# Will this change to a Trainium2 kernel pass its check?

The kernel runs 3 model parts in a row (gpt2xl, stablelm, starcoder3) on the 8 cores of one Trainium2 chip. It is written with Tile and Bass and kept as a source tree under src/, which a build step joins into one file. The check builds it, runs it in the instruction-level simulator with the race detector on, and compares the outputs with a reference. The source before the change passes.

## The change

~~~diff
--- a/src/gpt2xl/head24.py
+++ b/src/gpt2xl/head24.py
@@ -39,9 +39,10 @@
     p = cx.arena.tile("p24", [96, 768], BF16)
     sums, low = (cx.arena.tile("small", [96, 1], F32, i) for i in (7, 8))
     softmax.exponentials(cx, p, sums, s, 1.0, low)
+    yield from pause(2)
     nc.vector.reciprocal(sums, sums)
     nc.vector.tensor_scalar_mul(p, p, sums)
-    yield from pause(3)
+    yield
     pt = cx.arena.tile("pt24", [96, 8, 96], BF16)
     turned = cx.arena.bank("tr", [96, 8, 96], BF16)
     for r in range(8):
--- a/src/schedule.py
+++ b/src/schedule.py
@@ -57,10 +57,10 @@
         st.y0 = {j: cx.ex.boxes[f"y0_{j}"] if j < 2 else gathered[j - 2] for j in range(6)}
         st.y0T = cx.arena.tile("y0T", [128, 13, 96], BF16)
         weave(mlp_up.chunk(cx, st, "A"), (ln2.chunk(cx, st, "B"), 2))
-        plan2.down_loads(cx, st2)
         run_stages(mlp_down.tile(cx, st, "A", 0), mlp_down.tile(cx, st, "A", 1), mlp_up.local(cx, st, "B"))
         weave(mlp_up.chunk(cx, st, "B"), mlp_down.finish(cx, st, "A", (0, 1)))
-        plan3.query_loads(cx, st3, after=st.y0[1])
+        plan2.down_loads(cx, st2, after=st.y0[1])
+        plan3.query_loads(cx, st3)
         plan3.value_loads(cx, st3)
         cx.ex.open(tiles(cx, BOXES2), plan2.PUSHES + plan3.EARLY_PUSHES)
         run_stages(norm2.run(cx, st2, st.y0), gate_up.run(cx, st2))
@@ -68,6 +68,7 @@
         qkv3.rotation(cx, st3)
         cache.start(cx, st3)
         run_stages(down2.run(cx, st2, ("spec16", "spec8")), cache.run(cx, st3))
+        down2.scatter(cx, st2)
         plan3.o_loads(cx, st3, after=cx.ex.boxes["spec8"])
         cx.ex.open(tiles(cx, BOXES3) | {"y0_rest": gathered[:], "y1_gathered": gathered1[:]}, plan.LATE_PUSHES + plan2.LATE_PUSHES + plan3.PUSHES)
         third_layer(cx, st, st2, st3)
@@ -90,17 +91,17 @@
     ln2.start(cx, st)
     mlp_up.start(cx, st)
     weave(attention.tiles(cx, st, c), chain(head24.attend(cx, st), oproj.chunk(cx, st, "A")))
-    norm = ln2.chunk(cx, st, "A")
+    norm, project = ln2.chunk(cx, st, "A"), oproj.chunk(cx, st, "B")
     steps(norm, 3)
-    weave(norm, oproj.chunk(cx, st, "B"))
-    run_stages(mlp_up.local(cx, st, "A"))
+    steps(project, 1)
+    run_stages(norm, project, mlp_up.local(cx, st, "A"))
 def third_layer(cx, st, st2, st3):
     weave(norm3.run(cx, st3, st.y0[0]), mlp_down.tile(cx, st, "B", 2))
-    run_stages(qkv3.run(cx, st3))
-    run_stages(norm3.residual(cx, st3), output2.run(cx, st2, st.rows["A"]), mlp_down.tile(cx, st, "B", 3))
-    weave(chain(scores.queries(cx, st3), scores.new_keys(cx, st3), scores.run(cx, st3)), chain(mlp_down.tile(cx, st, "B", 4), mlp_down.tile(cx, st, "B", 5)))
-    weave(mix.run(cx, st3), mlp_down.finish(cx, st, "B", (2, 3)))
-    run_stages(mlp_down.finish(cx, st, "B", (4, 5)))
+    run_stages(norm3.residual(cx, st3), qkv3.run(cx, st3))
+    run_stages(output2.run(cx, st2, st.rows["A"]), mlp_down.tile(cx, st, "B", 3))
+    attend = chain(scores.queries(cx, st3), scores.new_keys(cx, st3), scores.run(cx, st3), mix.run(cx, st3))
+    weave(attend, chain(mlp_down.tile(cx, st, "B", 4), mlp_down.tile(cx, st, "B", 5)))
+    run_stages(mlp_down.finish(cx, st, "B", (2, 3)), mlp_down.finish(cx, st, "B", (4, 5)))
     run_stages(mix.columns(cx, st3), oproj3.run(cx, st3))
 def tiles(cx, boxes):
     return {n: cx.arena.tile("box_" + n, s, *(t or [BF16])) for n, (s, _, _, *t) in boxes.items()}
--- a/src/stablelm/down.py
+++ b/src/stablelm/down.py
@@ -2,11 +2,13 @@
 from src.common.context import BF16
 from src.stablelm.config import D, DOWN_CUT, KT_HID
 def run(cx, st, boxes):
-    for j in (0, 1):
-        part = down.new_part(cx, D)
+    st.part = [down.new_part(cx, D), down.new_part(cx, D)]
+    for j, part in enumerate(st.part):
         yield from down.partial_rows(cx, part, lambda k, r: st.hid[:r, k, 128 * j : 128 * j + 128], KT_HID, st.wdn, D, DOWN_CUT)
         if j == 0:
             for name, rows in zip(boxes, (slice(1, 33, 2), slice(33, 49, 2))):
                 cx.ex.gather_rows(cx.ex.boxes[name], part[rows, :])
+def scatter(cx, st):
+    for j, part in enumerate(st.part):
         cx.ex.scatter_rows(cx.ex.boxes[f"d2_{j}"], part)
 
--- a/src/stablelm/plan.py
+++ b/src/stablelm/plan.py
@@ -27,6 +27,6 @@
         cx.stream.load(t, pieces, after=after, short=True)
         st.parts.append(t)
         st.wgu += [t[:, k] for k in range(hi - lo)]
-def down_loads(cx, st):
-    st.wdn = Weights(cx, "wdn2", [D], [((), cx.ins["stablelm_w_down"][:, :])], FF_OWN, (3,), pad=False)
+def down_loads(cx, st, after):
+    st.wdn = Weights(cx, "wdn2", [D], [((), cx.ins["stablelm_w_down"][:, :])], FF_OWN, (3,), pad=False, after=after)
 
--- a/src/starcoder3/plan.py
+++ b/src/starcoder3/plan.py
@@ -25,8 +25,8 @@
     v = {k[11:]: a for k, a in cx.ins.items() if k.startswith("starcoder3_")}
     return [("g3", [(0, 0, v["g_a"])]), ("b3", [(0, 0, v["b_a"])]), ("bq3", [(0, 0, v["b_q"])]), ("bkv3", [(0, 0, v["b_k"]), (0, 32, v["b_v"])]),
             *((n, [(0, 0, v[n][0]), (1, 0, v[n][0])]) for n in ("cos", "sin"))]
-def query_loads(cx, st, after):
-    st.wq = Weights(cx, "wq3", [OWN_COLS], [((), cx.ins["starcoder3_w_q"][:, :])], D, (12,), after=after)
+def query_loads(cx, st):
+    st.wq = Weights(cx, "wq3", [OWN_COLS], [((), cx.ins["starcoder3_w_q"][:, :])], D, (12,))
 def key_value_loads(cx, st, after):
     ins = cx.ins
     st.wkv = Weights(cx, "wkv3", [2, 32], [((i,), ins["starcoder3_" + n][:, :]) for i, n in enumerate(("w_k", "w_v"))], D, after=after)
~~~

## Review

The diff moves plan2.down_loads, takes after= from plan3.query_loads, splits down2.scatter out of down2.run in src/stablelm/down.py, replaces the weave of ln2 chunk A and oproj chunk B by run_stages, and regroups third_layer. What is the full order of loads, opens and stages around these hunks?

~~~text
$ cat -n src/schedule.py | sed -n '1,80p'
1	from contextlib import ExitStack
2	from types import SimpleNamespace
3	from src.common.arena import Arena, Region, dtype_bytes
4	from src.common.consts import Consts, Vectors
5	from src.common.context import BF16, Context
6	from src.common.exchange import Exchange
7	from src.common.stream import Stream
8	from src.common.weave import by_hand, chain, run as run_stages, steps, weave
9	from src.gpt2xl import attention, head24, ln1, ln2, mlp_down, mlp_up, oproj, plan, qkv
10	from src.gpt2xl.config import D, STEPS
11	from src.stablelm import down as down2, gate_up, norm as norm2, output as output2, plan as plan2
12	from src.stablelm.config import D as D2
13	from src.starcoder3 import cache, mix, norm as norm3, oproj as oproj3, plan as plan3, qkv as qkv3, scores
14	PHASES = ["ln1", "qkv", "attn", "ob", "dn", "mlpB", "l2n", "l2a", "l2b", "l3a", "l3b", "l3c"]
15	RINGS = {"acc": [(0, 1), (1, 1)], "tr": [(2, 1)], "mix": [(3, 1)], "wide": [(4, 2), (6, 2)], "half": [(4, 1), (6, 1)],
16	         "quad": [(4, 1), (5, 1), (6, 1), (7, 1)], "odd": [(5, 1), (7, 1)], "triple": [(4, 3)], "pair": [(0, 2)]}
17	BOXES2 = plan2.BOXES | plan3.EARLY_BOXES
18	BOXES3 = plan.LATE_BOXES | plan3.BOXES
19	ALL_BOXES = plan.BOXES | plan.MIDDLE_BOXES | BOXES2 | BOXES3
20	COMMON = [
21	    Region("ones", 256, "ln1", "l3c"), Region("ident", 256, "ln1", "l3c"), Region("causal", 256, "ln1", "attn"),
22	    Region("stack16", 32, "ln1", "l3c"), Region("stack8", 32, "ln1", "l3c"), *(Region(f"vec{i}", 256, "ln1", "l3c") for i in range(4)), *(Region(f"vec{i}_rows", 128, "ln1", "qkv") for i in range(4)),
23	    *(Region("ln_" + n, b, "ln1", "mlpB", 4) for n, b in (("stats", 128), ("mv", 8), ("bits", 4), ("var", 4), ("low", 4))),
24	]
25	def run(tc, ins, outs):
26	    cx = Context(tc, ins, outs)
27	    cx.core, cx.parts, cx.lows = tc.nc.partition_id(), 0, 0
28	    with ExitStack() as stack:
29	        boxes = [Region("box_" + n, shape_bytes(s, *t), a, b) for n, (s, a, b, *t) in ALL_BOXES.items()]
30	        cx.arena = Arena(tc, stack, COMMON + plan.REGIONS + plan2.REGIONS + plan3.REGIONS + boxes, PHASES, RINGS)
31	        cx.stream = Stream(cx)
32	        layers(cx)
33	def layers(cx):
34	    nc = cx.nc
35	    st, st2, st3 = SimpleNamespace(x={}, x2={}, hid={}, sums={}, mix={}, rows={}), SimpleNamespace(wgu=[], parts=[]), SimpleNamespace()
36	    ln1.load(cx, st, ("own",), ("sync", "scalar"))
37	    ln1.load(cx, st, (0, 1))
38	    cx.consts, cx.vec = Consts(cx), Vectors()
39	    vectors = [cx.vec.load(cx, "vec0", plan.early_vectors(cx), "scalar")]
40	    plan.small_loads(cx, st)
41	    plan.qkv_loads(cx, st)
42	    ln1.load(cx, st, (2, 3, 4, 5))
43	    plan.last_head_loads(cx, st)
44	    plan.o_loads(cx, st)
45	    plan.up_loads(cx, st)
46	    ln1.start(cx, st)
47	    cx.ex = Exchange(cx)
48	    cx.ex.open(tiles(cx, plan.BOXES), plan.PUSHES)
49	    qkv.start(cx, st)
50	    oproj.start(cx, st)
51	    head24.start(cx, st)
52	    with by_hand(cx):
53	        first_half(cx, st, st2, st3, vectors)
54	        gathered = nc.dram_tensor("y0_gathered", [4, 128, D], BF16)
55	        gathered1 = nc.dram_tensor("y1_gathered", [2, 128, D2], BF16)
56	        cx.ex.open(tiles(cx, plan.MIDDLE_BOXES), plan.MIDDLE_PUSHES)
57	        st.y0 = {j: cx.ex.boxes[f"y0_{j}"] if j < 2 else gathered[j - 2] for j in range(6)}
58	        st.y0T = cx.arena.tile("y0T", [128, 13, 96], BF16)
59	        weave(mlp_up.chunk(cx, st, "A"), (ln2.chunk(cx, st, "B"), 2))
60	        plan2.down_loads(cx, st2)
61	        run_stages(mlp_down.tile(cx, st, "A", 0), mlp_down.tile(cx, st, "A", 1), mlp_up.local(cx, st, "B"))
62	        weave(mlp_up.chunk(cx, st, "B"), mlp_down.finish(cx, st, "A", (0, 1)))
63	        plan3.query_loads(cx, st3, after=st.y0[1])
64	        plan3.value_loads(cx, st3)
65	        cx.ex.open(tiles(cx, BOXES2), plan2.PUSHES + plan3.EARLY_PUSHES)
66	        run_stages(norm2.run(cx, st2, st.y0), gate_up.run(cx, st2))
67	        plan3.key_loads(cx, st3)
68	        qkv3.rotation(cx, st3)
69	        cache.start(cx, st3)
70	        run_stages(down2.run(cx, st2, ("spec16", "spec8")), cache.run(cx, st3))
71	        plan3.o_loads(cx, st3, after=cx.ex.boxes["spec8"])
72	        cx.ex.open(tiles(cx, BOXES3) | {"y0_rest": gathered[:], "y1_gathered": gathered1[:]}, plan.LATE_PUSHES + plan2.LATE_PUSHES + plan3.PUSHES)
73	        third_layer(cx, st, st2, st3)
74	    cx.ex.close()
75	def first_half(cx, st, st2, st3, vectors):
76	    a, b, c = STEPS
77	    ln1.statistics(cx, st)
78	    vectors += [cx.vec.load(cx, f"vec{i + 1}", v(cx)) for i, v in enumerate((plan.late_vectors, plan2.vectors, plan3.vectors))]
79	    cx.vec.turn(cx, vectors[0])
80	    run_stages(ln1.normalize(cx, st, a), ln1.columns(cx, st, a, "quad"), qkv.third_head(cx, st))
~~~

The first schedule.py hunk moves wdn2 to just before wq3 and wq3 loses after=st.y0[1], lines 60 to 64; run_stages and weave are imported from src/common/weave.py at line 8. What regions, phases and box tables does src/starcoder3/plan.py declare for wq3, and what follows query_loads there?

~~~text
$ cat -n src/starcoder3/plan.py | sed -n '1,60p'
1	from src.common.arena import Region
2	from src.common.context import BF16
3	from src.common.stream import Weights
4	from src.starcoder3.config import BLOCKS, D, HEAD, KEYS, OWN_COLS, PAIRS, TOKENS, Y1
5	EIGHT = ("core_a", "core_b", "hbm")
6	SHARDS = {"starcoder3_" + n: s for n, s in {
7	    "w_q": (None, EIGHT), "b_q": (EIGHT,), "w_k": (None, EIGHT), "b_k": (EIGHT,), "w_v": (None, EIGHT), "b_v": (EIGHT,),
8	    "k_past": (EIGHT, None, None, None), "v_past": (EIGHT, None, None, None), "w_o": (None, EIGHT), "b_o": (EIGHT,)}.items()}
9	REGIONS = [
10	    Region("wq3", 24 * OWN_COLS * 2, "mlpB", "l3a"), Region("wkv3", 24 * 64 * 2, "attn", "l3a"), Region("wo3", 24 * OWN_COLS * 2, "l3a", "l3c"),
11	    Region("kn", BLOCKS * 128 * 2, "l2b", "l3a", 6), Region("kT3", PAIRS * KEYS * 2, "l2b", "l3b"), Region("v3", BLOCKS * 128 * 2, "mlpB", "l3c", PAIRS),
12	    Region("rot", 256, "l2b", "l3b"), Region("sgn", 4, "l2b", "l3a"), Region("bo3", OWN_COLS * 2, "mlpB", "l3b"),
13	    Region("x3T", 768, "l3a", "l3b"), Region("h3T", 1152, "l3a", "l3a"), Region("x3r", D * 2, "l3b", "l3b"), Region("x3o", OWN_COLS * 4, "l3b", "l3c"),
14	    *(Region("ln3" + n, size, "l3a", "l3a") for n, size in (("_c", 1536), ("_sq", 768), ("_t", 1536), ("_mean", 96), ("_rstd", 96), ("_bits", 96))),
15	    Region("q3T", 3 * TOKENS * 2, "l3a", "l3a"), Region("kv3T", TOKENS * 2, "l3a", "l3a"), Region("q3r", 448 * 2, "l3a", "l3b"),
16	    Region("qp", PAIRS * 32 * 2, "l3b", "l3b"), Region("kn3", PAIRS * 2, "l3b", "l3b"),
17	    Region("p3", KEYS * 2, "l3b", "l3c", 2), Region("pt3", BLOCKS * 128 * 2, "l3c", "l3c", 2), Region("ptl", 256, "l3c", "l3c", 2),
18	    Region("mix3", 144, "l3c", "l3c"), Region("mix3r", OWN_COLS * 2, "l3c", "l3c"), Region("m3T", 24 * TOKENS * 2, "l3c", "l3c"), Region("y2o", OWN_COLS * 2, "l3c", "l3c"), Region("y2c", 144, "l3c", "l3c", 2),
19	]
20	EARLY_BOXES = {"spec16": ([128, Y1], "l2n", "l3a"), "spec8": ([64, Y1], "l2n", "l3a")}
21	BOXES = {"q3": ([24, OWN_COLS], "l3a", "l3b"), "kv3": ([1, 3, 2, 8, 32], "l3a", "l3c"), "m3": ([24, 8, OWN_COLS], "l3a", "l3c"),
22	         "y2": ([24, 8, OWN_COLS], "l3a", "l3c")}
23	EARLY_PUSHES, PUSHES = 2, 2 + 1 + 1
24	def vectors(cx):
25	    v = {k[11:]: a for k, a in cx.ins.items() if k.startswith("starcoder3_")}
26	    return [("g3", [(0, 0, v["g_a"])]), ("b3", [(0, 0, v["b_a"])]), ("bq3", [(0, 0, v["b_q"])]), ("bkv3", [(0, 0, v["b_k"]), (0, 32, v["b_v"])]),
27	            *((n, [(0, 0, v[n][0]), (1, 0, v[n][0])]) for n in ("cos", "sin"))]
28	def query_loads(cx, st, after):
29	    st.wq = Weights(cx, "wq3", [OWN_COLS], [((), cx.ins["starcoder3_w_q"][:, :])], D, (12,), after=after)
30	def key_value_loads(cx, st, after):
31	    ins = cx.ins
32	    st.wkv = Weights(cx, "wkv3", [2, 32], [((i,), ins["starcoder3_" + n][:, :]) for i, n in enumerate(("w_k", "w_v"))], D, after=after)
33	def cache_pieces(dst, cache, i):
34	    src = cache[i // 2, i % 2].rearrange("(p b) e -> p b e", b=BLOCKS)
35	    return [(dst[:, a:b], src[:, a:b]) for a, b in ((0, 4), (4, 8), (8, 11))]
36	def key_loads(cx, st):
37	    st.kn = [cx.arena.tile("kn", [128, BLOCKS, HEAD], BF16, i) for i in range(PAIRS)]
38	    for i, k in enumerate(st.kn):
39	        cx.stream.load(k, cache_pieces(k, cx.ins["starcoder3_k_past"], i))
40	def value_loads(cx, st):
41	    st.v = [cx.arena.tile("v3", [128, BLOCKS, HEAD], BF16, i) for i in range(PAIRS)]
42	    for i in range(PAIRS):
43	        cx.stream.load(st.v[i], cache_pieces(st.v[i], cx.ins["starcoder3_v_past"], i))
44	    st.bo = cx.arena.tile("bo3", [TOKENS, OWN_COLS], BF16)
45	    cx.stream.load(st.bo, [(st.bo, cx.ins["starcoder3_b_o"][:].partition_broadcast(TOKENS))])
46	def o_loads(cx, st, after):
47	    st.wo = Weights(cx, "wo3", [OWN_COLS], [((), cx.ins["starcoder3_w_o"][:, :])], D, (12,), after=after)
~~~

wq3 lives mlpB to l3a, x3r is declared l3b to l3b and x3o l3b to l3c, while h3T, q3T and ln3 regions live only in l3a; the diff puts norm3.residual ahead of qkv3.run. How does src/common/arena.py, imported by this file, place regions?

~~~text
$ cat -n src/common/arena.py | sed -n '1,75p'
1	import random
2	from dataclasses import dataclass
3	PARTITION_BYTES = 212_480
4	BANK_BYTES = 2048
5	@dataclass(frozen=True)
6	class Region:
7	    name: str
8	    bytes: int
9	    first: str
10	    last: str
11	    slots: int = 1
12	    @property
13	    def span(self):
14	        return -(-self.bytes // 32) * 32 * self.slots
15	def place(regions, live, rank):
16	    placed, offsets, top = [], {}, 0
17	    for r in sorted(regions, key=rank):
18	        a, b = live[r.name]
19	        at = 0
20	        for lo, hi, first, last in placed:
21	            if first <= b and a <= last and lo < at + r.span:
22	                at = max(at, hi)
23	        offsets[r.name] = at
24	        top = max(top, at + r.span)
25	        placed.append((at, at + r.span, a, b))
26	        placed.sort()
27	    return offsets, top
28	def fit(regions, phases, tries=400):
29	    live = {r.name: (phases.index(r.first), phases.index(r.last)) for r in regions}
30	    best = None
31	    for seed in range(tries):
32	        shake = random.Random(seed)
33	        weight = {r.name: r.span * (1 + (seed > 0) * shake.uniform(-0.6, 0.6)) for r in regions}
34	        offsets, top = place(regions, live, lambda r: (-weight[r.name], r.name))
35	        if best is None or top < best[1]:
36	            best = offsets, top
37	        if top <= PARTITION_BYTES:
38	            return best
39	    raise AssertionError(f"SBUF plan needs {best[1]} bytes per partition")
40	class Arena:
41	    def __init__(self, tc, stack, regions, phases, rings):
42	        self.regions = {r.name: r for r in regions}
43	        self.offsets, self.top = fit(regions, phases)
44	        self.sbuf = stack.enter_context(tc.sbuf_pool(name="arena", bufs=1))
45	        self.psum = stack.enter_context(tc.psum_pool(name="banks", bufs=1))
46	        self.rings, self.turn, self.made = rings, dict.fromkeys(rings, 0), 0
47	    def tile(self, name, shape, dtype, slot=0, at=0):
48	        r = self.regions[name]
49	        size = dtype_bytes(dtype)
50	        for n in shape[1:]:
51	            size *= n
52	        assert at + size <= r.bytes and slot < r.slots, (name, shape, at + size, r.bytes)
53	        self.made += 1
54	        where = self.offsets[name] + slot * (r.span // r.slots) + at
55	        return self.sbuf.tile(list(shape), dtype, offset=where, name=f"{name}_{self.made}", tag=f"{name}_{self.made}")
56	    def bank(self, ring, shape, dtype):
57	        runs = self.rings[ring]
58	        first, count = runs[self.turn[ring] % len(runs)]
59	        self.turn[ring] += 1
60	        size = dtype_bytes(dtype)
61	        for n in shape[1:]:
62	            size *= n
63	        assert size <= count * BANK_BYTES, (ring, shape)
64	        self.made += 1
65	        return self.psum.tile(list(shape), dtype, offset=first * BANK_BYTES, name=f"{ring}_{self.made}", tag=f"{ring}_{self.made}")
66	def dtype_bytes(dtype):
67	    return 4 if "32" in str(dtype) else 2
~~~

The function place in arena.py lets two regions share bytes when their phase spans do not meet, lines 20 to 22, and Arena.tile passes the fixed offset to sbuf.tile at line 55; what happens to uses left of an older tile is not shown there. What tiles does norm3.residual take, and which l3a tiles does norm3.run leave alive, in src/starcoder3/norm.py?

~~~text
$ cat -n src/starcoder3/norm.py | sed -n '1,60p'
1	from src.common import down, evac, mm, norms
2	from src.common.context import ALU, BF16, F32
3	from src.stablelm.config import COLUMNS, y0_columns
4	from src.starcoder3.config import D, EPS, KT, OWN_COLS, TOKENS, Y1
5	def run(cx, st, y0):
6	    nc, c = cx.nc, cx.consts
7	    x = cx.arena.bank("acc", [128, 16, TOKENS], F32)
8	    residual = lambda m: [(y0[0:48, col : col + n], c.ident[0:48, 1:48:2], slice(base, base + n)) for col, n, base in y0_columns(m)]
9	    boxes = [(cx.ex.boxes["spec16"], 0), (cx.ex.boxes["spec8"], 16)]
10	    down.sum_in_columns(cx, x, residual, boxes, [c.stack16, c.stack8], COLUMNS)
11	    st.x = cx.arena.tile("x3T", [128, 16, TOKENS], BF16)
12	    evac.copy(cx, st.x, x, act=False)
13	    yield
14	    st.h = cx.arena.tile("h3T", [128, 24, TOKENS], BF16)
15	    work = cx.arena.tile("ln3_c", [128, 16, TOKENS], F32)
16	    yield from norms.columns(cx, st.h, st.x, work, KT, D, EPS, cx.vec("g3", 0, 24), cx.vec("b3", 0, 24), "ln3")
17	def residual(cx, st):
18	    nc = cx.nc
19	    turned = cx.arena.bank("wide", [TOKENS, Y1], BF16)
20	    for m, col, n in COLUMNS:
21	        mm.transpose(cx, turned[:, col : col + n], st.x[:, m, :])
22	    rows = cx.arena.tile("x3r", [TOKENS, D], BF16)
23	    evac.copy(cx, rows[:, :Y1], turned)
24	    evac.copy(cx, rows[:, Y1:], turned[:, : D - Y1])
25	    st.xo = cx.arena.tile("x3o", [TOKENS, OWN_COLS], F32)
26	    nc.vector.tensor_tensor(st.xo, rows[:, cx.own(0, OWN_COLS, OWN_COLS)], st.bo, ALU.add)
27	    yield
~~~

norm3.residual takes x3r and x3o at lines 22 and 25 and reads x3T; norm3.run leaves h3T and x3T. The diff runs residual ahead of qkv3.run, in one run_stages. Which l3a regions does src/starcoder3/qkv.py still read or allocate after its first yield?

~~~text
$ cat -n src/starcoder3/qkv.py | sed -n '1,50p'
1	from src.common import evac, mm
2	from src.common.context import ALU, BF16, F32
3	from src.starcoder3.config import HEAD, OWN_COLS, TOKENS
4	def rotation(cx, st):
5	    nc, ident = cx.nc, cx.consts.ident
6	    sgn = cx.arena.tile("sgn", [128, 1], F32)
7	    nc.vector.tensor_copy(sgn, cx.vec("sin"))
8	    nc.vector.tensor_scalar_mul(sgn[64:128], sgn[64:128], -1.0)
9	    st.rot = cx.arena.tile("rot", [128, 128], BF16)
10	    nc.vector.tensor_scalar_mul(st.rot, ident, cx.vec("cos"))
11	    for a, b in ((slice(0, 64), slice(64, 128)), (slice(64, 128), slice(0, 64))):
12	        nc.vector.scalar_tensor_tensor(st.rot[:, a], ident[:, b], sgn, st.rot[:, a], ALU.mult, ALU.add)
13	def run(cx, st):
14	    acc = cx.arena.bank("mix", [128, 4, TOKENS], F32)
15	    qT = cx.arena.tile("q3T", [128, 3, TOKENS], BF16)
16	    kvT = cx.arena.tile("kv3T", [64, TOKENS], BF16)
17	    for h in range(3):
18	        mm.accumulate(cx, acc[:, h], [(st.wq[k][:, HEAD * h : HEAD * h + HEAD], st.h[:, k, :]) for k in range(24)])
19	        evac.shift(cx, qT[:, h], acc[:, h], cx.vec("bq3", h))
20	        yield
21	    mm.accumulate(cx, acc[0:64, 3], [(st.wkv[k].rearrange("p i c -> p (i c)"), st.h[:, k, :]) for k in range(24)])
22	    evac.shift(cx, kvT, acc[0:64, 3], cx.vec("bkv3")[0:64])
23	    yield
24	    turned = cx.arena.bank("acc", [TOKENS, 448], F32)
25	    for h in range(3):
26	        cx.nc.tensor.matmul(turned[:, HEAD * h : HEAD * h + HEAD], qT[:, h], st.rot, start=True, stop=True)
27	    cx.nc.tensor.matmul(turned[:, OWN_COLS:], kvT, cx.consts.ident[0:64, 0:64], start=True, stop=True)
28	    rows = cx.arena.tile("q3r", [TOKENS, 448], BF16)
29	    evac.copy(cx, rows, turned)
30	    cx.ex.scatter_rows(cx.ex.boxes["q3"], rows[:, :OWN_COLS])
31	    cx.ex.push(cx.ex.boxes["kv3"], rows[:, OWN_COLS:], "R (S t u) (i c) -> S u t i R c", "rearrange", S=8, t=3, u=1, i=2, c=32)
32	    yield
~~~

qkv3.run reads h3T, wq3 and wkv3 at lines 18 and 21 and allocates l3a tiles q3T and kv3T at lines 15 and 16, so the new order takes x3r (l3b) before or amid them. From arena.py lines 15 to 39: which regions and boxes with which bytes and phases compete for x3r's and x3o's place?

~~~text
$ grep -rnE 'Region\(|BOXES[0-9]* = |^ +"[a-z0-9_{}]+": \(\[|^(D|TOKENS|OWN_COLS|BLOCKS|PAIRS|KEYS|Y1|FF|FF_OWN|KT|KT_HID|D_OWN|ROWS|[A-Z_]+(, [A-Z_0-9]+)+) = ' src
src/starcoder3/config.py:1:TOKENS, D, OWN_COLS, Y1 = 24, 3072, 384, 2048
src/starcoder3/config.py:2:SEQS, PAST, HEAD, GROUP = 3, 1408, 128, 12
src/starcoder3/config.py:3:KEYS = PAST + 1
src/starcoder3/config.py:4:BLOCKS = PAST // 128
src/starcoder3/config.py:5:PAIRS = 2 * SEQS
src/starcoder3/config.py:6:EPS, SCALE = 1e-5, 0.088388348
src/starcoder3/config.py:7:KT = [(k % 16, 128) for k in range(24)]
src/starcoder3/plan.py:10:    Region("wq3", 24 * OWN_COLS * 2, "mlpB", "l3a"), Region("wkv3", 24 * 64 * 2, "attn", "l3a"), Region("wo3", 24 * OWN_COLS * 2, "l3a", "l3c"),
src/starcoder3/plan.py:11:    Region("kn", BLOCKS * 128 * 2, "l2b", "l3a", 6), Region("kT3", PAIRS * KEYS * 2, "l2b", "l3b"), Region("v3", BLOCKS * 128 * 2, "mlpB", "l3c", PAIRS),
src/starcoder3/plan.py:12:    Region("rot", 256, "l2b", "l3b"), Region("sgn", 4, "l2b", "l3a"), Region("bo3", OWN_COLS * 2, "mlpB", "l3b"),
src/starcoder3/plan.py:13:    Region("x3T", 768, "l3a", "l3b"), Region("h3T", 1152, "l3a", "l3a"), Region("x3r", D * 2, "l3b", "l3b"), Region("x3o", OWN_COLS * 4, "l3b", "l3c"),
src/starcoder3/plan.py:14:    *(Region("ln3" + n, size, "l3a", "l3a") for n, size in (("_c", 1536), ("_sq", 768), ("_t", 1536), ("_mean", 96), ("_rstd", 96), ("_bits", 96))),
src/starcoder3/plan.py:15:    Region("q3T", 3 * TOKENS * 2, "l3a", "l3a"), Region("kv3T", TOKENS * 2, "l3a", "l3a"), Region("q3r", 448 * 2, "l3a", "l3b"),
src/starcoder3/plan.py:16:    Region("qp", PAIRS * 32 * 2, "l3b", "l3b"), Region("kn3", PAIRS * 2, "l3b", "l3b"),
src/starcoder3/plan.py:17:    Region("p3", KEYS * 2, "l3b", "l3c", 2), Region("pt3", BLOCKS * 128 * 2, "l3c", "l3c", 2), Region("ptl", 256, "l3c", "l3c", 2),
src/starcoder3/plan.py:18:    Region("mix3", 144, "l3c", "l3c"), Region("mix3r", OWN_COLS * 2, "l3c", "l3c"), Region("m3T", 24 * TOKENS * 2, "l3c", "l3c"), Region("y2o", OWN_COLS * 2, "l3c", "l3c"), Region("y2c", 144, "l3c", "l3c", 2),
src/starcoder3/plan.py:20:EARLY_BOXES = {"spec16": ([128, Y1], "l2n", "l3a"), "spec8": ([64, Y1], "l2n", "l3a")}
src/starcoder3/plan.py:21:BOXES = {"q3": ([24, OWN_COLS], "l3a", "l3b"), "kv3": ([1, 3, 2, 8, 32], "l3a", "l3c"), "m3": ([24, 8, OWN_COLS], "l3a", "l3c"),
src/starcoder3/plan.py:22:         "y2": ([24, 8, OWN_COLS], "l3a", "l3c")}
src/starcoder3/plan.py:23:EARLY_PUSHES, PUSHES = 2, 2 + 1 + 1
src/schedule.py:17:BOXES2 = plan2.BOXES | plan3.EARLY_BOXES
src/schedule.py:18:BOXES3 = plan.LATE_BOXES | plan3.BOXES
src/schedule.py:19:ALL_BOXES = plan.BOXES | plan.MIDDLE_BOXES | BOXES2 | BOXES3
src/schedule.py:21:    Region("ones", 256, "ln1", "l3c"), Region("ident", 256, "ln1", "l3c"), Region("causal", 256, "ln1", "attn"),
src/schedule.py:22:    Region("stack16", 32, "ln1", "l3c"), Region("stack8", 32, "ln1", "l3c"), *(Region(f"vec{i}", 256, "ln1", "l3c") for i in range(4)), *(Region(f"vec{i}_rows", 128, "ln1", "qkv") for i in range(4)),
src/schedule.py:23:    *(Region("ln_" + n, b, "ln1", "mlpB", 4) for n, b in (("stats", 128), ("mv", 8), ("bits", 4), ("var", 4), ("low", 4))),
src/schedule.py:29:        boxes = [Region("box_" + n, shape_bytes(s, *t), a, b) for n, (s, a, b, *t) in ALL_BOXES.items()]
src/common/context.py:3:ACT, ALU, AX = mybir.ActivationFunctionType, mybir.AluOpType, mybir.AxisListType
src/gpt2xl/config.py:2:TOKENS, D, HEAD, FF = 768, 1600, 64, 6400
src/gpt2xl/config.py:3:HEADS_OWN, OWN = 3, 16
src/gpt2xl/config.py:6:FF_OWN, FF_LOCAL = 768, 256
src/gpt2xl/config.py:11:KT = ktiles(D)
src/gpt2xl/plan.py:8:    Region("x", 3200, "ln1", "qkv", 5), Region("n", 3200, "ln1", "qkv", 3), Region("xo", 3200, "ln1", "qkv"), Region("no", 3200, "ln1", "qkv"),
src/gpt2xl/plan.py:9:    Region("hT", 19968, "ln1", "qkv"), Region("hTo", 2496, "ln1", "qkv"), Region("xbT", 4992, "ln1", "attn"),
src/gpt2xl/plan.py:10:    Region("w3", 14976, "ln1", "qkv"), Region("w2", 3328, "ln1", "qkv"), Region("w24", 4992, "ln1", "qkv"), Region("wo", 41600, "ln1", "attn"),
src/gpt2xl/plan.py:11:    Region("wup", 19968, "ln1", "mlpB"), Region("wupL", 6656, "ln1", "dn"),
src/gpt2xl/plan.py:12:    Region("wdn", 19200, "attn", "l3c"), Region("wdnL", 6400, "attn", "l3c"),
src/gpt2xl/plan.py:13:    Region("qk", 1536, "ln1", "attn", 5), Region("v", 2304, "ln1", "attn"),
src/gpt2xl/plan.py:14:    Region("p", 1536, "qkv", "attn", 3), Region("pt", 1536, "qkv", "attn", 2), Region("mixr", 384, "qkv", "attn", 2),
src/gpt2xl/plan.py:15:    Region("small", 32, "ln1", "l3c", 9),
(65 lines in all)
~~~

The list gives x3r 6144 bytes (3072 columns of bf16), x3o 1536, h3T 1152, wq3 18432, wkv3 3072, but it stops inside src/gpt2xl/plan.py, so placement is not yet computable. What are the other regions, boxes and push counts there from line 8, including the small, p24 and pt24 tiles of the head24 hunk?

~~~text
$ cat -n src/gpt2xl/plan.py | sed -n '1,48p'
1	import numpy as np
2	from src.common.arena import Region
3	from src.common.context import BF16, F32
4	from src.common.stream import Weights
5	from src.gpt2xl.config import CHUNKS, D, FF_LOCAL, FF_OWN, LAST_HEAD, QKV, own_span, span
6	LN2_PHASES = {"A": ("attn", "attn"), "B": ("ob", "ob")}
7	REGIONS = [
8	    Region("x", 3200, "ln1", "qkv", 5), Region("n", 3200, "ln1", "qkv", 3), Region("xo", 3200, "ln1", "qkv"), Region("no", 3200, "ln1", "qkv"),
9	    Region("hT", 19968, "ln1", "qkv"), Region("hTo", 2496, "ln1", "qkv"), Region("xbT", 4992, "ln1", "attn"),
10	    Region("w3", 14976, "ln1", "qkv"), Region("w2", 3328, "ln1", "qkv"), Region("w24", 4992, "ln1", "qkv"), Region("wo", 41600, "ln1", "attn"),
11	    Region("wup", 19968, "ln1", "mlpB"), Region("wupL", 6656, "ln1", "dn"),
12	    Region("wdn", 19200, "attn", "l3c"), Region("wdnL", 6400, "attn", "l3c"),
13	    Region("qk", 1536, "ln1", "attn", 5), Region("v", 2304, "ln1", "attn"),
14	    Region("p", 1536, "qkv", "attn", 3), Region("pt", 1536, "qkv", "attn", 2), Region("mixr", 384, "qkv", "attn", 2),
15	    Region("small", 32, "ln1", "l3c", 9),
16	    Region("p24", 1536, "attn", "attn"), Region("pt24", 1536, "attn", "attn"),
17	    Region("kvr", 256, "qkv", "attn"), Region("q24", 192, "ln1", "attn"), Region("k24", 1536, "ln1", "attn"),
18	    Region("mask24", 1536, "ln1", "attn"), Region("keys24", 3072, "ln1", "ln1"), Region("tok24", 4, "ln1", "ln1"),
19	    Region("mixT", 2496, "ln1", "attn"), Region("h2o", 2496, "attn", "dn"),
20	    Region("hidA", 3072, "ob", "dn"), Region("hidB", 6144, "mlpB", "l3c"), Region("hidL", 384, "attn", "l3c"),
21	    Region("part", 4096, "dn", "l3c", 2), Region("xd", 4992, "attn", "l3c"),
22	    Region("y0T", 2496, "dn", "l3c"), Region("y0r", 3200, "dn", "l3c"), Region("y0rB", 3200, "l3b", "l3c", 2),
23	    Region("bv", 384, "ln1", "qkv"), Region("bkv", 256, "ln1", "qkv"),
24	    Region("ln2A_x", 4 * 13 * 32, "attn", "attn"), Region("ln2B_x", 4 * 13 * 64, "attn", "ob"),
25	    *(Region("ln2" + c + s, n * own_span(c)[1] * 13, *LN2_PHASES[c]) for c in CHUNKS for s, n in (("_t", 4), ("_sq", 2))),
26	    *(Region("ln2" + c + s, 4 * own_span(c)[1], *LN2_PHASES[c]) for c in CHUNKS for s in ("_mean", "_rstd", "_bits")),
27	]
28	BOXES = {"stats1": ([128, 6, 2], "ln1", "qkv", F32), "kv24": ([96, 8, 128], "ln1", "attn"), "mix": ([128, 8, QKV], "ln1", "attn"), "h2A": ([128, 8, 13, 32], "ln1", "ob")}
29	MIDDLE_BOXES = {"stats2": ([128, 2, 2], "ob", "l2n", F32), "h2B": ([128, 8, 13, 64], "ob", "mlpB"), **{f"part{j}": ([128, D], "ob", "dn") for j in (0, 1)},
30	                "y0_0": ([128, D], "ob", "l3a"), "y0_1": ([128, D], "ob", "l2n")}
31	LATE_BOXES = {f"part{j}": ([128, D], "l3a", "l3c") for j in range(2, 6)}
32	PUSHES, MIDDLE_PUSHES, LATE_PUSHES = 1 + 1 + 6 + 1, 1 + 2 + 2 + 1, 8
33	def early_vectors(cx):
34	    v = {k[7:]: a for k, a in cx.ins.items() if k.startswith("gpt2xl_")}
35	    q, k = v["b_q"], v["b_k"]
36	    return [("g_a", [(0, 0, v["g_a"])]), ("b_a", [(0, 0, v["b_a"])]), ("q01", [(0, 0, q[cx.own(0, QKV, 128)])]), ("k01", [(0, 0, k[cx.own(0, QKV, 128)])]),
37	            ("q2", [(0, 0, q[cx.own(128, QKV, 64)]), (1, 0, k[cx.own(128, QKV, 64)])]), ("q24", [(0, 0, q[LAST_HEAD:])]), ("b_o", [(0, 0, v["b_o"])])]
38	def late_vectors(cx):
39	    v = {k[7:]: a for k, a in cx.ins.items() if k.startswith("gpt2xl_")}
40	    return [*((n, [(0, 0, v[n])]) for n in ("g_m", "b_m", "b_down")), ("b_up", [(0, 0, v["b_up"][cx.own(0, FF_OWN, FF_OWN)])]),
41	            ("b_upL", [(0, 0, v["b_up"][8 * FF_OWN :])])]
42	def small_loads(cx, st):
43	    ins, load = cx.ins, cx.stream.load
44	    st.bv = cx.arena.tile("bv", [128, QKV], BF16)
45	    load(st.bv, [(st.bv, ins["gpt2xl_b_v"][cx.own(0, QKV, QKV)].partition_broadcast(128))], ("scalar",))
46	    st.bkv = cx.arena.tile("bkv", [96, 2, 64], BF16)
47	    load(st.bkv, [(st.bkv[:, i], ins["gpt2xl_" + n][LAST_HEAD:].partition_broadcast(96)) for i, n in enumerate(("b_k", "b_v"))], ("scalar",))
48	    numbers = np.array([[128 * j + 16 * c + a for j in range(6) for a in range(16)] for c in range(8)], np.float32)
~~~

src/gpt2xl/plan.py gave its regions and boxes: part is two slots of 4096 bytes over dn to l3c, p24 and pt24 are separate attn regions. The stablelm regions, needed to place x3r against h3T, and wdn2's phases are still unseen. What bytes and phases does src/stablelm/plan.py declare, with which pushes?

~~~text
$ cat -n src/stablelm/plan.py | sed -n '1,32p'
1	from src.common.arena import Region
2	from src.common.context import BF16
3	from src.common.stream import Weights, tiled
4	from src.stablelm.config import D, FF_OWN, GATE, UP, WIDTH, Y0
5	EIGHT = ("core_a", "core_b", "hbm")
6	SHARDS = {"stablelm_w_gate": (None, EIGHT), "stablelm_w_up": (None, EIGHT), "stablelm_w_down": (EIGHT, None)}
7	REGIONS = [
8	    Region("wgu", 16 * WIDTH * 2, "attn", "l2a"), Region("wdn2", 6 * D * 2, "mlpB", "l2b"),
9	    Region("n2", 3200, "l2n", "l2n", 2), Region("h2T", 16 * 192 * 2, "l2n", "l2a"),
10	    Region("silu", 768, "l2a", "l2a", 2), Region("hid2", 6 * 256 * 2, "l2a", "l2b"),
11	    Region("y1T", 1024, "l3b", "l3c"), Region("y1r", 4096, "l3b", "l3c"),
12	]
13	BOXES = {"d2_0": ([128, D], "l2n", "l3c"), "d2_1": ([128, D], "l2n", "l3c")}
14	PUSHES, LATE_PUSHES = 2, 2
15	def vectors(cx):
16	    return [(n + "2", [(0, 0, v[:Y0]), (25, 0, v[Y0 + 384 :]), (26, 0, v[Y0 : Y0 + 384])]) for n in "gb" for v in [cx.ins[f"stablelm_{n}_m"]]]
17	def gate_up_loads(cx, st, parts, after=None):
18	    for lo, hi in ((4 * p, 4 * p + 4) for p in parts):
19	        t = cx.arena.tile("wgu", [128, hi - lo, WIDTH], BF16, at=lo * WIDTH * 2)
20	        pieces = []
21	        for name, at in (("w_gate", GATE), ("w_up", UP)):
22	            w, out = cx.ins["stablelm_" + name], slice(at, at + FF_OWN)
23	            if lo < 12:
24	                pieces += tiled(t[:, :, out], w[128 * lo : 128 * hi], 128 * (hi - lo))
25	            else:
26	                pieces += [(t[0:64, 0, out], w[1536:Y0]), (t[64:128, 0, out], w[Y0 + 384 :])] + tiled(t[:, 1:4, out], w[Y0 : Y0 + 384], 384)
27	        cx.stream.load(t, pieces, after=after, short=True)
28	        st.parts.append(t)
29	        st.wgu += [t[:, k] for k in range(hi - lo)]
30	def down_loads(cx, st):
31	    st.wdn = Weights(cx, "wdn2", [D], [((), cx.ins["stablelm_w_down"][:, :])], FF_OWN, (3,), pad=False)
~~~

src/stablelm/plan.py shows wdn2 over mlpB to l2b. A largest-first placement of the regions likely exceeds the 212480 limit, so arena.fit likely takes a shaken seed and offsets cannot be derived by hand. What do the docs say of a tile at a fixed offset that overlaps an older tile with reads still to come?

~~~text
$ grep -rnE 'overlap|offset=|still (live|in use|to come)|stale|releas' docs
(library or docs, not printed)
~~~

docs/SKILL.md line 167 pointed at tiles with a chosen offset for a kernel short of SBUF or PSUM whose tiles are partly never in use at once; it did not state what a late read of the older tile does. Which lines of lib/concourse state the rule for overlapping tiles in a pool with offsets?

~~~text
$ grep -rnE '(tile|releas|offset).*(overlap|share.* bytes|same bytes)|(overlap|share.* bytes|same bytes).*(tile|releas|offset)|manual_schedule' lib/concourse
(library or docs, not printed)
~~~

The search pointed to lib/concourse/tile_autobufs.py line 3614, an error text about live tiles that overlap at a chosen placement, and to line 3791 on waits for earlier releases. Around 3614, what makes two pinned tiles count as live together, by which order, and is the outcome a refusal or a wait?

~~~text
$ cat -n lib/concourse/tile_autobufs.py | sed -n '3560,3632p'
(library or docs, not printed)
~~~

Lines 3592 to 3619 of tile_autobufs.py refuse, by an assertion, a tile packed on bytes with accesses ahead, and say a writer that waits on a later release is the edge that can close a cycle; whether fixed-offset tiles take that path was not shown. tile_rust.pyi holds manual_schedule at line 667. What does that stub say of offset, release and deadlock?

~~~text
$ grep -rnE 'offset|overlap|[Dd]eadlock|cycle|releas|program order|earlier tile' lib/concourse/tile_rust.pyi
(library or docs, not printed)
~~~

The stub shows a tile offset parameter at line 128, tile pool releases at 174 and generate_releases at 729, but not the rule for a late read of an overlapped tile. Exact offsets also remain unread, because a largest-first placement likely exceeds 212480 bytes. Does the check on the changed kernel report that x3r or x3o waits on an l3a tile?

## Verdict

1. The change puts norm3.residual before qkv3.run, delays wdn2, splits down2.scatter off, and regroups the first half and the third layer.
2. Before, residual came after qkv3.run (schedule.py diff). Its tiles are x3r, l3b to l3b, and x3o, l3b to l3c (starcoder3/plan.py:13). h3T, q3T, kv3T, wq3 and wkv3 end in l3a (plan.py:10-15). arena.py:20-22 lets spans that do not meet share bytes, and this was sound in that order.
3. Now residual takes x3r and x3o (norm.py:22, 25) while h3T, wq3 and wkv3 still have the matmuls of qkv.py:18 and 21 ahead, and q3T and kv3T are taken later (qkv.py:15-16). No phase in plan.py was widened. If bytes are shared, x3r must wait for a release that lies ahead. For tiles placed by the packer of auto_bufs, tile_autobufs.py:3592-3601 describes such a wait as the kind that can close a cycle; whether fixed offsets take that path was not shown. Offsets were not computed, so the overlap is likely, not shown.
4. wdn2 (mlpB to l2b) is loaded later but within its phases; the order of its queue stays open.
5. down2's two parts match the two slots of part (gpt2xl/plan.py:21), and the scatter stands ahead of third_layer; down.new_part was not read.
6. Open: banks of ln2 and oproj, y0rB slots in mlp_down.finish, the head24 pause. The third step weighs most: deadlock.

Forecast: deadlock.

## The check

~~~text
tile_stack_gpt2xl_stablelm_starcoder3.py: 37 modules, 1265 lines
E   concourse.bass_interp.DeadlockException: Deadlock detected!
E   Tile x3r_392_3032 (needed by I-3033, InstTensorCopy from src/common/evac.py:9) is waiting for a slot of tag 'x3r_392' (without tag= or offset=, a tile's tag is its name) of pool 'arena' (bufs=1); live tiles on the bytes of that tag's free slots: h3T_378_2910.
E   If tiles on the same bytes must be live at the same time, give one of them other bytes, for example with offset= or a larger ring window.
Core 0 deadlocked waiting for tile slot x3r_392_3032 (space=SB, bytes=786432, tag=Some("x3r_392_arena_102")) in I-3033
(cores stuck: [0]; every core's waits and its program are in check.log)
1 failed
~~~

## Finding the cause

The check reports that x3r waits for bytes of live h3T, the overlap named as the main risk in the verdict; in this run that wait ended in a deadlock at the build. Where across src are x3r, x3o, h3T and the xo and h fields taken and last read, so that the phases can be set right?

~~~text
$ grep -rnE 'x3r|x3o|h3T|\.xo\b|st3?\.h\b|norm3\.' src
src/starcoder3/mix.py:28:    rows = cx.arena.tile("mix3r", [24, OWN_COLS], BF16)
src/starcoder3/norm.py:14:    st.h = cx.arena.tile("h3T", [128, 24, TOKENS], BF16)
src/starcoder3/norm.py:16:    yield from norms.columns(cx, st.h, st.x, work, KT, D, EPS, cx.vec("g3", 0, 24), cx.vec("b3", 0, 24), "ln3")
src/starcoder3/norm.py:22:    rows = cx.arena.tile("x3r", [TOKENS, D], BF16)
src/starcoder3/norm.py:25:    st.xo = cx.arena.tile("x3o", [TOKENS, OWN_COLS], F32)
src/starcoder3/norm.py:26:    nc.vector.tensor_tensor(st.xo, rows[:, cx.own(0, OWN_COLS, OWN_COLS)], st.bo, ALU.add)
src/starcoder3/plan.py:13:    Region("x3T", 768, "l3a", "l3b"), Region("h3T", 1152, "l3a", "l3a"), Region("x3r", D * 2, "l3b", "l3b"), Region("x3o", OWN_COLS * 4, "l3b", "l3c"),
src/starcoder3/plan.py:18:    Region("mix3", 144, "l3c", "l3c"), Region("mix3r", OWN_COLS * 2, "l3c", "l3c"), Region("m3T", 24 * TOKENS * 2, "l3c", "l3c"), Region("y2o", OWN_COLS * 2, "l3c", "l3c"), Region("y2c", 144, "l3c", "l3c", 2),
src/starcoder3/qkv.py:18:        mm.accumulate(cx, acc[:, h], [(st.wq[k][:, HEAD * h : HEAD * h + HEAD], st.h[:, k, :]) for k in range(24)])
src/starcoder3/qkv.py:21:    mm.accumulate(cx, acc[0:64, 3], [(st.wkv[k].rearrange("p i c -> p (i c)"), st.h[:, k, :]) for k in range(24)])
src/starcoder3/oproj.py:18:    nc.vector.tensor_tensor(y, turned.rearrange("t m c -> t (m c)"), st.xo, ALU.add)
src/schedule.py:99:    weave(norm3.run(cx, st3, st.y0[0]), mlp_down.tile(cx, st, "B", 2))
src/schedule.py:100:    run_stages(norm3.residual(cx, st3), qkv3.run(cx, st3))
~~~

The check's message names x3r at evac.py:9 against h3T, while schedule.py in src now holds the changed order. What is the exact order of norm3.run, norm3.residual, qkv3.run and the later stages there?

~~~text
$ cat -n src/schedule.py | sed -n '60,118p'
60	        run_stages(mlp_down.tile(cx, st, "A", 0), mlp_down.tile(cx, st, "A", 1), mlp_up.local(cx, st, "B"))
61	        weave(mlp_up.chunk(cx, st, "B"), mlp_down.finish(cx, st, "A", (0, 1)))
62	        plan2.down_loads(cx, st2, after=st.y0[1])
63	        plan3.query_loads(cx, st3)
64	        plan3.value_loads(cx, st3)
65	        cx.ex.open(tiles(cx, BOXES2), plan2.PUSHES + plan3.EARLY_PUSHES)
66	        run_stages(norm2.run(cx, st2, st.y0), gate_up.run(cx, st2))
67	        plan3.key_loads(cx, st3)
68	        qkv3.rotation(cx, st3)
69	        cache.start(cx, st3)
70	        run_stages(down2.run(cx, st2, ("spec16", "spec8")), cache.run(cx, st3))
71	        down2.scatter(cx, st2)
72	        plan3.o_loads(cx, st3, after=cx.ex.boxes["spec8"])
73	        cx.ex.open(tiles(cx, BOXES3) | {"y0_rest": gathered[:], "y1_gathered": gathered1[:]}, plan.LATE_PUSHES + plan2.LATE_PUSHES + plan3.PUSHES)
74	        third_layer(cx, st, st2, st3)
75	    cx.ex.close()
76	def first_half(cx, st, st2, st3, vectors):
77	    a, b, c = STEPS
78	    ln1.statistics(cx, st)
79	    vectors += [cx.vec.load(cx, f"vec{i + 1}", v(cx)) for i, v in enumerate((plan.late_vectors, plan2.vectors, plan3.vectors))]
80	    cx.vec.turn(cx, vectors[0])
81	    run_stages(ln1.normalize(cx, st, a), ln1.columns(cx, st, a, "quad"), qkv.third_head(cx, st))
82	    weave(qkv.chunk(cx, st, a), (chain(ln1.normalize(cx, st, ("own", *b)), ln1.columns(cx, st, "own", "odd"), ln1.columns(cx, st, b, "odd")), 2))
83	    second = chain(head24.project(cx, st), ln1.normalize(cx, st, c), ln1.columns(cx, st, c, "odd"), ln1.residual(cx, st))
84	    weave(qkv.chunk(cx, st, b), (attention.tiles(cx, st, a), 2), (second, 2))
85	    weave(qkv.chunk(cx, st, c), (attention.tiles(cx, st, b), 2))
86	    plan.down_loads(cx, st)
87	    plan2.gate_up_loads(cx, st2, (0, 1, 2, 3))
88	    plan3.key_value_loads(cx, st3, after=cx.ex.boxes["h2A"])
89	    for v in vectors[1:]:
90	        cx.vec.turn(cx, v)
91	    ln2.start(cx, st)
92	    mlp_up.start(cx, st)
93	    weave(attention.tiles(cx, st, c), chain(head24.attend(cx, st), oproj.chunk(cx, st, "A")))
94	    norm, project = ln2.chunk(cx, st, "A"), oproj.chunk(cx, st, "B")
95	    steps(norm, 3)
96	    steps(project, 1)
97	    run_stages(norm, project, mlp_up.local(cx, st, "A"))
98	def third_layer(cx, st, st2, st3):
99	    weave(norm3.run(cx, st3, st.y0[0]), mlp_down.tile(cx, st, "B", 2))
100	    run_stages(norm3.residual(cx, st3), qkv3.run(cx, st3))
101	    run_stages(output2.run(cx, st2, st.rows["A"]), mlp_down.tile(cx, st, "B", 3))
102	    attend = chain(scores.queries(cx, st3), scores.new_keys(cx, st3), scores.run(cx, st3), mix.run(cx, st3))
103	    weave(attend, chain(mlp_down.tile(cx, st, "B", 4), mlp_down.tile(cx, st, "B", 5)))
104	    run_stages(mlp_down.finish(cx, st, "B", (2, 3)), mlp_down.finish(cx, st, "B", (4, 5)))
105	    run_stages(mix.columns(cx, st3), oproj3.run(cx, st3))
106	def tiles(cx, boxes):
107	    return {n: cx.arena.tile("box_" + n, s, *(t or [BF16])) for n, (s, _, _, *t) in boxes.items()}
108	def shape_bytes(shape, dtype=BF16):
109	    size = dtype_bytes(dtype)
110	    for n in shape[1:]:
111	        size *= n
112	    return size
~~~

run_stages decides whether residual ends before qkv3.run starts, and that was not yet shown by any printed line; it comes from src/common/weave.py, imported at schedule.py line 8. Does run step through its generators one after another, or in turns?

~~~text
$ cat -n src/common/weave.py | sed -n '1,50p'
1	from concourse import mybir
2	ORDERED = {mybir.EngineType.PE, mybir.EngineType.Activation, mybir.EngineType.DVE}
3	def by_hand(cx):
4	    return cx.tc.manual_schedule(engines=ORDERED)
5	def chain(*stages):
6	    for s in stages:
7	        yield from s
8	def pause(n):
9	    for _ in range(n):
10	        yield
11	def steps(stage, n):
12	    for _ in range(n):
13	        next(stage)
14	def run(*stages):
15	    for s in stages:
16	        for _ in s:
17	            pass
18	def weave(*stages):
19	    live = [s if isinstance(s, tuple) else (s, 1) for s in stages]
20	    while live:
21	        for s in list(live):
22	            for _ in range(s[1]):
23	                if next(s[0], live) is live:
24	                    live.remove(s)
25	                    break
~~~

weave.run steps its stages one after another, at lines 14 to 17, so residual at schedule.py line 100 takes x3r and x3o before qkv3.run begins. norm.py holds the readers of x3r; oproj.py line 18 reads xo. Does the kernel pass once plan.py states these phases?

The message names x3r_392, which needs bytes that h3T_378 still occupies. schedule.py:100, set by the change, runs norm3.residual to its end before qkv3.run, because weave.run exhausts its stages in turn (weave.py:14-17). norm.py:22 therefore takes x3r while h3T still has the matmul reads of qkv.py:18 and 21 ahead. starcoder3/plan.py:13 still says that x3r lives l3b to l3b and h3T l3a to l3a, so arena.py:20-22 saw spans that do not meet and gave both the same bytes. The copy into x3r waits for a release of h3T, whose last reads come after it in the order of schedule.py:100. x3o, declared from l3b, carries the same wrong start and is taken at norm.py:25.

~~~diff
--- a/src/starcoder3/plan.py
+++ b/src/starcoder3/plan.py
@@ -10,7 +10,7 @@
     Region("wq3", 24 * OWN_COLS * 2, "mlpB", "l3a"), Region("wkv3", 24 * 64 * 2, "attn", "l3a"), Region("wo3", 24 * OWN_COLS * 2, "l3a", "l3c"),
     Region("kn", BLOCKS * 128 * 2, "l2b", "l3a", 6), Region("kT3", PAIRS * KEYS * 2, "l2b", "l3b"), Region("v3", BLOCKS * 128 * 2, "mlpB", "l3c", PAIRS),
     Region("rot", 256, "l2b", "l3b"), Region("sgn", 4, "l2b", "l3a"), Region("bo3", OWN_COLS * 2, "mlpB", "l3b"),
-    Region("x3T", 768, "l3a", "l3b"), Region("h3T", 1152, "l3a", "l3a"), Region("x3r", D * 2, "l3b", "l3b"), Region("x3o", OWN_COLS * 4, "l3b", "l3c"),
+    Region("x3T", 768, "l3a", "l3b"), Region("h3T", 1152, "l3a", "l3a"), Region("x3r", D * 2, "l3a", "l3a"), Region("x3o", OWN_COLS * 4, "l3a", "l3c"),
     *(Region("ln3" + n, size, "l3a", "l3a") for n, size in (("_c", 1536), ("_sq", 768), ("_t", 1536), ("_mean", 96), ("_rstd", 96), ("_bits", 96))),
     Region("q3T", 3 * TOKENS * 2, "l3a", "l3a"), Region("kv3T", TOKENS * 2, "l3a", "l3a"), Region("q3r", 448 * 2, "l3a", "l3b"),
     Region("qp", PAIRS * 32 * 2, "l3b", "l3b"), Region("kn3", PAIRS * 2, "l3b", "l3b"),
~~~

The arena likely still finds a placement under 212480 bytes, x3r and x3o should get bytes apart from h3T, wq3 and wkv3, the build should pass the place where it stopped, and the check should pass. The remaining risk is an SBUF plan that no longer fits in l3a.

~~~text
tile_stack_gpt2xl_stablelm_starcoder3.py: 37 modules, 1265 lines
Relative error of output 0 in the simulator: 3.837e-03
Relative error of output 1 in the simulator: 5.463e-03
Relative error of output 2 in the simulator: 6.047e-03
1 passed
~~~

## Why

The changed schedule.py:100 runs norm3.residual to its end before qkv3.run, since weave.run exhausts its stages in turn. Residual takes x3r (norm.py:22) while the matmuls of qkv.py:18 and 21 have still to read h3T. starcoder3/plan.py:13 declared x3r in l3b but h3T in l3a, so arena.py:20-22 could let them share bytes. The first check stopped at the build: x3r waited for a slot whose bytes live h3T held. Declaring x3r in l3a alone and x3o from l3a on made the check pass with the new order kept. One patch changed both phases, so x3o's part is not isolated.

In these runs, x3r taken before h3T's last reads failed with its phase declared after h3T's and held with both in l3a; taken after those reads, it held in l3b.

Read before the verdict: src/schedule.py:1-80, src/starcoder3/plan.py:1-60, src/common/arena.py:1-75, src/starcoder3/norm.py:1-60, src/starcoder3/qkv.py:1-50, src/gpt2xl/plan.py:1-48, src/stablelm/plan.py:1-32, lib/concourse/tile_autobufs.py:3560-3632.
